# Will this change to a Trainium2 kernel pass its check?

The kernel runs 3 model parts in a row (cnx2, whispe, mpt1b) on the 8 cores of one Trainium2 chip. It is written with Tile and Bass and kept as a source tree under src/, which a build step joins into one file. The check builds it, runs it in the instruction-level simulator with the race detector on, and compares the outputs with a reference. The source before the change passes.

## The change

~~~diff
--- a/src/cnx2/conv.py
+++ b/src/cnx2/conv.py
@@ -14,7 +14,7 @@
             marks = {}
             for j in range(TAPS):
                 out, tap = t["diag"][:, k * TAPS + j, :], t["cols1"][:, COL_TAPS + j * 8 + k:COL_TAPS + j * 8 + k + 1]
-                if j < 4:
+                if j < 4 - k % 2:
                     marks[0] = dve.mark(nc.vector.tensor_scalar_mul(out, ident[:], tap))
                 elif j < 6:
                     marks[1] = act.mark(nc.scalar.activation(out, ident[:], ACT.Copy, scale=tap))
@@ -28,7 +28,7 @@
             ps = bank[:]
             for k in range(4):
                 at = (4 * half + k) * 128
-                m = nc.tensor.matmul(ps[:, k * WINDOW:(k + 1) * WINDOW], t["xw"][:, at:at + 128], t["move"][:, :], start=True, stop=True)
+                m = nc.tensor.matmul(ps[:, k * WINDOW:(k + 1) * WINDOW], t["xw"][:, at:at + 128], t["move"][:124, :], start=True, stop=True)
             m = pe.mark(m)
             lane, copy = ((act, nc.scalar.copy), (dve, nc.vector.tensor_copy))[half]
             lane.wait(m)
--- a/src/cnx2/plan.py
+++ b/src/cnx2/plan.py
@@ -9,7 +9,7 @@
     "xT0": ("s1", 0, [128, 4, 102], BF), "xT1": ("s1", 832, [128, 4, 102], BF), "z1": ("s1", 1664, [96, 1024], BF),
     "hs1a": ("s1", 3712, [128, 4, 96], BF), "hs1b": ("s1", 4480, [128, 4, 96], BF),
     "xr1": ("s1", 5248, [96, 1024], BF), "ls1": ("s1", 7296, [128, 1024], BF),
-    "rows1": ("s1", 9344, [72, 128], BF), "move": ("s1", 9600, [124, 102], BF), "move32": ("s1", 11040, [124, 102], F32),
+    "rows1": ("s1", 9344, [72, 128], BF), "move": ("s1", 9600, [128, 102], BF), "move32": ("s1", 11040, [128, 102], F32),
     "junk1": ("s1", 9856, [128, 384], BF),
     "st1": ("s1", 10624, [96, 2, 6], F32), "mv1": ("s1", 10688, [96, 2], F32), "rs1": ("s1", 10720, [96, 1], F32),
     "nm1": ("s1", 10752, [96, 1], F32), "sq1": ("s1", 10784, [128, 8], F32), "size1": ("s1", 10816, [128, 4], F32),
--- a/src/common/consts.py
+++ b/src/common/consts.py
@@ -16,8 +16,8 @@
     "brows": ("const", 4576, [128, 1024], BF), "power": ("const", 6624, [128, 2], F32),
 }
 def window_table():
-    r, i, j = np.arange(8)[:, None, None], np.arange(124)[None, :, None], np.arange(102)[None, None, :]
-    return (92 * r + i == 96 * r - 3 + j).astype(np.float32)
+    r, i, j = np.arange(8)[:, None, None], np.arange(128)[None, :, None], np.arange(102)[None, None, :]
+    return ((92 * r + i == 96 * r - 3 + j) & (i < 124)).astype(np.float32)
 def identities(nc, t):
     make_identity(nc, t["ident"][:])
     nc.vector.memset(t["ones"][:], 1.0)
--- a/src/common/warm.py
+++ b/src/common/warm.py
@@ -1,7 +1,7 @@
-def warm(g, n, bank, data):
+def warm(g, n, bank, data, by="ident"):
     t, L, nc = g.t, g.lanes, g.nc
     with L.section(f"warm{L.pe.n}") as done:
         for i in range(n):
-            m = nc.tensor.matmul(bank[:], t["ident"][:], data[:, 0, :512], start=True, stop=True)
-        done(L.pe.mark(m), t["ident"], data, bank)
+            m = nc.tensor.matmul(bank[:], t[by][:], data[:, :512] if len(data.shape) == 2 else data[:, 0, :512], start=True, stop=True)
+        done(L.pe.mark(m), t[by], data, bank)
 
--- a/src/schedule.py
+++ b/src/schedule.py
@@ -28,7 +28,9 @@
     nc, t, st = g.nc, g.t, g.stream
     st.issue("load.window", load1.window(g))
     st.issue("load.vectors1", load1.vectors(g), queue=nc.scalar)
+    act_table(g, ACT.Gelu_apprx_tanh)
     consts.identities(nc, t)
+    warm(g, 8, g.banks[5], t["brows"], by="ones")
     st.issue("load.up1", load1.up_weights(g))
     g.K, g.V = load3.cache(g, "K"), load3.cache(g, "V")
     g.wo2, g.mlp2, g.w3 = load2.out_weights(g), load2.mlp(g), load3.weights(g)
@@ -41,7 +43,7 @@
         flip(g, c, (b[3 + c % 2 * 2], b[4 + c % 2 * 2]))
     columns(g, "2", t["rows2"], config2.N_COLS, b[7], t["cols2"])
     warm(g, 4, b[7], t["wup1a"])
-    st.issue("load.down1", load1.down_weights(g) + g.K[3:5] + load1.residual(g) + load2.qkv_weights(g) + g.wo2[:1], after=[t["h1b"]])
+    st.issue("load.down1", load1.down_weights(g) + g.K[3:5] + load1.residual(g) + load2.qkv_weights(g), after=[t["h1b"]])
     consts.selections(g.nc, t)
     fold(g)
     up(g)
@@ -55,7 +57,7 @@
         down(g, c)
         send(g, c)
     down(g, 3)
-    st.issue("load.V1", g.V[1:2], after=[t["yr12"]])
+    st.issue("load.V1", g.V[1:2] + g.wo2[:1], after=[t["yr12"]])
     merge(g, False)
 def enter_whispe(g):
     t, b, st = g.t, g.banks, g.stream
@@ -71,12 +73,12 @@
     warm(g, 6, b[7], t["wdn1"])
     st.issue("load.o2", g.wo2[1:] + g.mlp2[:1] + load3.vectors(g), after=[t["h2b"]])
     qkv(g)
-    g.root.collect("y0", t["y0"], 4)
 def first_rows(g):
     t, b, st = g.t, g.banks, g.stream
     scores, biggest, soft, weigh, value, keep = (
         (lambda q, f=f: f(g, q)) for f in (attend.scores, attend.biggest, attend.soft, attend.weigh, attend.value, attend.keep))
     scores(0), biggest(0), soft(0), scores(1), scores(2), weigh(0), biggest(1), value(0), keep(0)
+    g.root.collect("y0", t["y0"], 4)
     st.issue("load.w3", g.mlp2[1:] + g.w3, after=[t["rmixA"]])
     soft(1), biggest(2), scores(3)
     for q in range(1, 7):
@@ -91,19 +93,18 @@
             keep(q - 2)
         if q == 4:
             oproj(g, True, b[0])
+    pair_norm(g, "_A", b[0][:], t["zA"], b[0], config2.EPS, keep=t["x2A"])
     act_table(g, ACT.Gelu_apprx_tanh)
-    pair_norm(g, "_A", b[0][:], t["zA"], b[0], config2.EPS, keep=t["x2A"])
     weigh(7), value(6), keep(5)
     to_channels(g, "whispe.chanA", t["zA"], (b[0], b[3]), (t["hAa"], t["hAb"]), (t["cols2"], config2.COL_GM), config2.COL_BM)
     value(7), keep(6), keep(7)
     mlp_first.up_down(g, b[0], b[2:4])
-    merge(g, True)
     columns(g, "3", t["rows3"], 16, b[3], t["cols3"])
     qkv3.slope_bias(g)
     clear_weights(g)
+    oproj(g, False, b[4])
     mlp_first.owned(g, b[0])
     st.issue("load.V", g.V[2:] + load3.out_weights(g), after=[t["rsA"]])
-    oproj(g, False, b[4])
     pair_norm(g, "_B", b[4][:], t["zB"], b[4], config2.EPS, keep=t["x2B"])
     to_channels(g, "whispe.chanB", t["zB"], b[5:7], (t["hsBa"], t["hsBb"]), (t["cols2"], config2.COL_GM), config2.COL_BM)
     for c in "ab":
@@ -112,29 +113,30 @@
 def next_token(g):
     t, b = g.t, g.banks
     pair_norm(g, "_3", t["y1A"][:], t["z3"], t["y1A"], config3.EPS)
-    act_table(g, ACT.Exp)
     qkv3.channels(g, b[1:3])
     qkv3.qkv(g, b[0], b[3])
-    scores(g, b[1], b[2])
-    mix(g, b[0], b[3], b[6])
-    g.root.collect("y0B", t["y0B"], 4)
-    act_table(g, ACT.Gelu_apprx_tanh)
     mlp.up(g, 0, b[4])
     mlp.up(g, 1, b[5])
-    out3.residual(g, b[1:3])
+    act_table(g, ACT.Exp)
+    scores(g, b[1], b[2])
+    act_table(g, ACT.Gelu_apprx_tanh)
+    mlp.up(g, 2, b[4])
+    mix(g, b[0], b[3], b[6])
+    mlp.up(g, 3, b[5])
+    mlp.down(g, 0, (b[2], b[4]))
+    mlp.down(g, 1, (b[5], b[7]))
+    out3.residual(g, (b[1], b[3]))
     out3.project(g, b[0])
-    mlp.up(g, 2, b[4])
-    mlp.up(g, 3, b[5])
+    mlp.down(g, 2, (b[2], b[4]))
+    mlp.down(g, 3, (b[5], b[7]))
+    out3.finish(g)
+    merge(g, True)
+    g.root.collect("y0B", t["y0B"], 4)
     g.root.store("y0", g.outs[0])
-    g.root.store("y0B", g.outs[0])
-    out3.finish(g)
-    mlp.down(g, 0, b[3:5])
-    mlp.down(g, 1, b[5:7])
-    mlp.down(g, 2, b[3:5])
-    mlp.down(g, 3, b[5:7])
     for c in range(2):
         mlp.total(g, c, b[c])
         g.root.store(f"y1{c}", g.outs[1])
+    g.root.store("y0B", g.outs[0])
 def act_table(g, func):
     with g.lanes.section(f"table.{func.name}"):
         g.lanes.act.mark(g.nc.scalar.preload_act_table(func))
--- a/src/whispe/attend.py
+++ b/src/whispe/attend.py
@@ -54,7 +54,7 @@
         dst = t["mixT"][:, 4 * (q % 2):4 * (q % 2) + 4, q // 2, :]
         done(L.dve.mark(nc.vector.tensor_scalar(dst, out[:, :64].rearrange("p (r i) -> p r i", i=16), bias, None, ALU.add)), t["mixT"], out, t["cols2"])
     if q == 0:
-        g.ex.gather(t["rmixA"][:], t["mixA"][:], "R p q -> S p R q")
+        g.ex.gather(t["rmixA"][:], t["mixA"][:], "R p q -> S p R q", alone=True)
     if q == 7:
         g.ex.scatter(t["rmix"][:], t["mixT"][:].rearrange("p s t i -> p (s t i)"), "R p (S c) -> S p R c")
 
~~~

## Review

The diff widens tiles move and move32 in src/cnx2/plan.py from 124 to 128 partitions and keeps their offsets 9600 and 11040, beside rows1 and junk1. This look, which follows from that hunk, asks what else lies in slot s1 near those bytes and how the plan's entries are written.

~~~text
$ cat -n src/cnx2/plan.py | sed -n '1,60p'
1	from src.cnx2.config import CHUNKS
2	from src.common.consts import BF, F32
3	PLAN = {
4	    "wup1a": ("wa", 0, [128, 4, 512], BF), "wup1b": ("wa", 4096, [128, 4, 512], BF), "wdn1": ("wa", 8192, [128, 4, 1024], BF),
5	    "xw": ("hd", 0, [124, 1024], BF), "hid1a": ("hd", 2048, [128, 4, 384], BF), "hid1b": ("hd", 5120, [128, 4, 384], BF),
6	    "diag": ("d", 0, [128, 56, 128], BF),
7	    **{f"{n}1{c}": (region, 2048 * tiles[0], [128, len(tiles), 1024], BF) for n, region in (("yp", "d"), ("yr", "yr")) for c, tiles in enumerate(CHUNKS)},
8	    "h1a": ("h1", 0, [128, 8, 4, 96], BF), "h1b": ("h1", 6144, [128, 8, 4, 96], BF),
9	    "xT0": ("s1", 0, [128, 4, 102], BF), "xT1": ("s1", 832, [128, 4, 102], BF), "z1": ("s1", 1664, [96, 1024], BF),
10	    "hs1a": ("s1", 3712, [128, 4, 96], BF), "hs1b": ("s1", 4480, [128, 4, 96], BF),
11	    "xr1": ("s1", 5248, [96, 1024], BF), "ls1": ("s1", 7296, [128, 1024], BF),
12	    "rows1": ("s1", 9344, [72, 128], BF), "move": ("s1", 9600, [124, 102], BF), "move32": ("s1", 11040, [124, 102], F32),
13	    "junk1": ("s1", 9856, [128, 384], BF),
14	    "st1": ("s1", 10624, [96, 2, 6], F32), "mv1": ("s1", 10688, [96, 2], F32), "rs1": ("s1", 10720, [96, 1], F32),
15	    "nm1": ("s1", 10752, [96, 1], F32), "sq1": ("s1", 10784, [128, 8], F32), "size1": ("s1", 10816, [128, 4], F32),
16	    "part1": ("s1", 10848, [128, 1], F32), "allp1": ("s1", 10880, [128, 8], F32), "tot1": ("s1", 10912, [128, 4], F32),
17	    "inv1": ("s1", 10944, [128, 1], F32), "sc1": ("s1", 10976, [128, 4], F32), "gs1": ("s1", 11008, [128, 4], F32),
18	    "y0": ("s2", 0, [128, 512], BF), "y0B": ("s2", 1024, [64, 512], BF),
19	}
20	ARRIVALS = ("h1a", "h1b", "allp1", "yr10", "yr11", "yr12", "yr13")
~~~

In src/cnx2/plan.py, move fills s1 bytes 9600 to 9804 (102 values of 2 bytes) and move32 11040 to 11448; junk1 starts at 9856, so these columns stay apart within s1. Following the diff's names, this look asks who writes and reads brows, ones, move, move32, window_table and the slot s1.

~~~text
$ grep -rnE 'brows|"ones"|"move|window_table|"s1"|load\.window|warm\(|"s2"' src
src/mpt1b/mix.py:23:        dve.wait(pe.mark(nc.tensor.matmul(b_d[:, :128], t["ones"][:], t["D3"][:], start=True, stop=True)))
src/mpt1b/mix.py:30:        done(m, *caches, pT, t["ones"], t["D3"], t["ident"], b_p, b_d, b_m)
src/mpt1b/plan.py:10:    "z3": ("s1", 0, [128, 512], BF),
src/mpt1b/plan.py:11:    "h3la": ("s1", 1024, [128, 4, 64], BF), "h3lb": ("s1", 1536, [128, 4, 64], BF), "h3ha": ("s1", 2048, [128, 4, 64], BF), "h3hb": ("s1", 2560, [128, 4, 64], BF),
src/mpt1b/plan.py:12:    "qT3": ("s1", 3072, [128, 128], BF), "prod3": ("s1", 3328, [128, 128], F32), "vT3": ("s1", 3840, [128, 128], F32),
src/mpt1b/plan.py:13:    "S3": ("s1", 4352, [128, 128], F32), "T3": ("s1", 4864, [128, 129], F32), "P3": ("s1", 5408, [128, 128], BF),
src/mpt1b/plan.py:14:    "D3": ("s1", 5920, [128, 128], BF), "mix3": ("s1", 6176, [128, 128], BF), "pT3": ("s1", 11584, [128, 2, 64, 2], BF),
src/mpt1b/plan.py:15:    "o3": ("s1", 6432, [128, 128], BF), "y1r": ("s1", 6944, [128, 1024], BF), "y2": ("s1", 8992, [128, 1024], BF),
src/mpt1b/plan.py:16:    "rows3": ("s1", 11264, [16, 128], BF), "mx3": ("s1", 11520, [128, 1], F32), "sm3": ("s1", 11552, [128, 1], F32),
src/main.py:32:            pid=nc.sync.partition_id(), moves=nc.inline_tensor(consts.window_table(), name="moves"),
src/cnx2/merge.py:11:            nc.tensor.matmul(out, t["pick"][:, 0, :rows], t["brows"][:, cols], start=False, stop=False)
src/cnx2/merge.py:17:        done(m, bank, t["ident"], t["xr1"], t["pick"], t["brows"], t["sel"], *(t[f"yr1{c}"] for c in chunks))
src/cnx2/plan.py:9:    "xT0": ("s1", 0, [128, 4, 102], BF), "xT1": ("s1", 832, [128, 4, 102], BF), "z1": ("s1", 1664, [96, 1024], BF),
src/cnx2/plan.py:10:    "hs1a": ("s1", 3712, [128, 4, 96], BF), "hs1b": ("s1", 4480, [128, 4, 96], BF),
src/cnx2/plan.py:11:    "xr1": ("s1", 5248, [96, 1024], BF), "ls1": ("s1", 7296, [128, 1024], BF),
src/cnx2/plan.py:12:    "rows1": ("s1", 9344, [72, 128], BF), "move": ("s1", 9600, [124, 102], BF), "move32": ("s1", 11040, [124, 102], F32),
src/cnx2/plan.py:13:    "junk1": ("s1", 9856, [128, 384], BF),
src/cnx2/plan.py:14:    "st1": ("s1", 10624, [96, 2, 6], F32), "mv1": ("s1", 10688, [96, 2], F32), "rs1": ("s1", 10720, [96, 1], F32),
src/cnx2/plan.py:15:    "nm1": ("s1", 10752, [96, 1], F32), "sq1": ("s1", 10784, [128, 8], F32), "size1": ("s1", 10816, [128, 4], F32),
src/cnx2/plan.py:16:    "part1": ("s1", 10848, [128, 1], F32), "allp1": ("s1", 10880, [128, 8], F32), "tot1": ("s1", 10912, [128, 4], F32),
src/cnx2/plan.py:17:    "inv1": ("s1", 10944, [128, 1], F32), "sc1": ("s1", 10976, [128, 4], F32), "gs1": ("s1", 11008, [128, 4], F32),
src/cnx2/plan.py:18:    "y0": ("s2", 0, [128, 512], BF), "y0B": ("s2", 1024, [64, 512], BF),
src/cnx2/conv.py:25:        pe.wait(dve.mark(nc.vector.tensor_copy(t["move"][:, :], t["move32"][:, :])))
src/cnx2/conv.py:31:                m = nc.tensor.matmul(ps[:, k * WINDOW:(k + 1) * WINDOW], t["xw"][:, at:at + 128], t["move"][:, :], start=True, stop=True)
src/cnx2/conv.py:44:        done((pe, pe.n), ident, t["diag"], t["xw"], t["move"], t["rows1"], b[0], b[6], b[7])
src/cnx2/conv.py:46:        done((dve, dve.n), ident, t["cols1"], t["diag"], t["move"], t["move32"], t["xT1"], b[6], b[7])
src/cnx2/fold.py:6:        k = L.dve.mark(nc.vector.tensor_mul(t["brows"][0:1, :], t["brows"][0:1, :], t["ls1"][0:1, :]))
src/cnx2/fold.py:7:        done(k, t["wdn1"], t["brows"], t["ls1"])
src/cnx2/load.py:4:    return [(t["move32"], [(t["move32"][:, :], g.moves[bass.ds(pid, 1), :, :].rearrange("a i j -> (a i) j"))]),
src/schedule.py:29:    st.issue("load.window", load1.window(g))
src/schedule.py:43:    warm(g, 4, b[7], t["wup1a"])
src/schedule.py:71:    warm(g, 6, b[7], t["wdn1"])
src/common/warm.py:1:def warm(g, n, bank, data):
src/common/arena.py:14:    ("s1", 12544),
src/common/arena.py:15:    ("s2", 23808),
src/common/consts.py:10:    "ident": ("const", 0, [128, 128], BF), "ident32": ("const", 256, [128, 128], F32), "ones": ("const", 768, [128, 128], BF),
src/common/consts.py:16:    "brows": ("const", 4576, [128, 1024], BF), "power": ("const", 6624, [128, 2], F32),
src/common/consts.py:18:def window_table():
src/common/consts.py:23:    nc.vector.memset(t["ones"][:], 1.0)
src/common/consts.py:26:    nc.vector.memset(t["brows"][:], 0.0)
(62 lines in all)
~~~

Those lines put xr1 at s1 5248 to 7296, while src/mpt1b/plan.py places P3, D3, mix3 and o3 from 5408 on in s1; merge lists xr1 in its done call at src/cnx2/merge.py:17, and the diff moves merge(g, True) into next_token after out3.finish. Hazards named: overlap of xr1 with these tiles, warm reading brows early, gather with alone, gelu and bank order. What does merge read for the second part?

~~~text
$ cat -n src/cnx2/merge.py | sed -n '1,30p'
1	from src.cnx2.config import CHUNKS
2	def merge(g, rest):
3	    t, L, nc, b = g.t, g.lanes, g.nc, g.banks
4	    pe, act, dve, pool = L.all
5	    rows, at, chunks, bank = (32, 64, (3,), b[7]) if rest else (64, 0, (0, 1, 2), b[6])
6	    with L.section("cnx2.merge" + "B" * rest) as done:
7	        half = [(bank[rows * h:rows * h + rows, :], slice(512 * h, 512 * h + 512)) for h in range(2)]
8	        for out, cols in half:
9	            nc.tensor.matmul(out, t["ident"][:96, at:at + rows], t["xr1"][:, cols], start=True, stop=False)
10	        for out, cols in half:
11	            nc.tensor.matmul(out, t["pick"][:, 0, :rows], t["brows"][:, cols], start=False, stop=False)
12	        for c in chunks:
13	            for n, tile in enumerate(CHUNKS[c]):
14	                for out, cols in half:
15	                    mm = nc.tensor.matmul(out, t["sel"][:, tile, :rows], t[f"yr1{c}"][:, n, cols], start=False, stop=(tile in (3, 5)))
16	        m = pe.mark(mm)
17	        done(m, bank, t["ident"], t["xr1"], t["pick"], t["brows"], t["sel"], *(t[f"yr1{c}"] for c in chunks))
18	        if rest:
19	            act.wait(m)
20	            done(act.mark(nc.scalar.copy(t["y0B"][:], bank[:64, :])), bank, t["y0B"])
~~~

The plan lines showed shared s1 bytes but not how the sharing is policed. The grep pointed at src/common/arena.py:14 for the size of s1. This look asks whether two tiles that share bytes get an order from arena code, and whether that order could make a cycle or leave a stale read.

~~~text
$ cat -n src/common/arena.py | sed -n '1,75p'
1	from concourse import mybir
2	SIZE = 212480
3	REGIONS, _at = {}, 0
4	for _name, _bytes in (
5	    ("const", 8192),
6	    ("wa", 16384),
7	    ("wb", 38912),
8	    ("ks", 32768),
9	    ("kt", 32768),
10	    ("d", 14336),
11	    ("h1", 12288),
12	    ("hd", 8192),
13	    ("yr", 12288),
14	    ("s1", 12544),
15	    ("s2", 23808),
16	):
17	    REGIONS[_name] = (_at, _bytes)
18	    _at += _bytes
19	assert _at <= SIZE, _at
20	class Arena:
21	    def __init__(self, nc, stack):
22	        self.nc = nc
23	        stack.enter_context(nc.sbuf_tensor("arena", [128, SIZE], mybir.dt.uint8))
24	        self.base = nc.sbuf_base - SIZE
25	        self.banks = [stack.enter_context(nc.psum_tensor(f"bank{i}", [128, 512], mybir.dt.float32)) for i in range(8)]
26	    def place(self, name, region, at, shape, dtype):
27	        size = mybir.dt.size(dtype)
28	        for n in shape[1:]:
29	            size *= n
30	        start, room = REGIONS[region]
31	        assert at % 32 == 0 and at + size <= room, (name, at, size, room)
32	        return self.nc.alloc_sbuf_tensor_at(name, shape, dtype, offset=self.base + start + at)
33	    def place_all(self, plan):
34	        return {n: self.place(n, *where) for n, where in plan.items()}
~~~

src/cnx2/merge.py:9 reads all 96 partitions of xr1 with rest True and yr13 at line 15; src/common/arena.py:26-34 places tiles by fixed offset and builds no order between overlapping names. Does src/mpt1b/plan.py, which the s1 grep listed, also reuse yr, and exactly which tiles cover xr1's bytes?

~~~text
$ cat -n src/mpt1b/plan.py | sed -n '1,40p'
1	from src.common.consts import BF, F32
2	from src.mpt1b.config import CHUNKS, PER
3	PLAN = {
4	    **{f"K{c}": ("ks", 4096 * c, [128, PER, 2, 128], BF) for c in range(CHUNKS)},
5	    **{f"V{c}": ("ks", 4096 * c, [128, PER, 2, 128], BF) for c in range(CHUNKS)},
6	    **{f"KT{c}": ("kt", 4096 * c, [128, PER, 2, 2, 64], BF) for c in range(CHUNKS)},
7	    "wq3": ("wa", 0, [128, 16, 256], BF), "wk3": ("wa", 8192, [128, 16, 256], BF), "wv3": ("d", 0, [128, 16, 256], BF),
8	    "wo3": ("yr", 0, [128, 16, 2, 128], BF),
9	    "rmix3": ("h1", 8192, [128, 8, 128], BF), "ry2": ("hd", 0, [128, 8, 128], BF),
10	    "z3": ("s1", 0, [128, 512], BF),
11	    "h3la": ("s1", 1024, [128, 4, 64], BF), "h3lb": ("s1", 1536, [128, 4, 64], BF), "h3ha": ("s1", 2048, [128, 4, 64], BF), "h3hb": ("s1", 2560, [128, 4, 64], BF),
12	    "qT3": ("s1", 3072, [128, 128], BF), "prod3": ("s1", 3328, [128, 128], F32), "vT3": ("s1", 3840, [128, 128], F32),
13	    "S3": ("s1", 4352, [128, 128], F32), "T3": ("s1", 4864, [128, 129], F32), "P3": ("s1", 5408, [128, 128], BF),
14	    "D3": ("s1", 5920, [128, 128], BF), "mix3": ("s1", 6176, [128, 128], BF), "pT3": ("s1", 11584, [128, 2, 64, 2], BF),
15	    "o3": ("s1", 6432, [128, 128], BF), "y1r": ("s1", 6944, [128, 1024], BF), "y2": ("s1", 8992, [128, 1024], BF),
16	    "rows3": ("s1", 11264, [16, 128], BF), "mx3": ("s1", 11520, [128, 1], F32), "sm3": ("s1", 11552, [128, 1], F32),
17	}
18	ARRIVALS = ("rmix3", "ry2")
~~~

wo3 fills yr 0 to 8192 (16 x 2 x 128 x 2 bytes), and P3 at 5408, D3 at 5920, mix3 at 6176, o3 at 6432 and y1r at 6944 all start inside xr1's 5248 to 7296, and y1r runs on to 8992. This look, following those names, asks which lines of src touch xr1, P3, D3, mix3, o3, y1r and y0B.

~~~text
$ grep -rnE '"(xr1|P3|D3|mix3|o3|y1r|y0B)"|def section|def overlap|def done|def collect|merge\(g' src
src/mpt1b/mix.py:15:                m = nc.tensor.transpose(ps[hp, 64 * q:64 * q + 64], t["P3"][hp, 64 * q:64 * q + 64], t["ident"][hp, hp])
src/mpt1b/mix.py:17:        done(m, t["P3"])
src/mpt1b/mix.py:23:        dve.wait(pe.mark(nc.tensor.matmul(b_d[:, :128], t["ones"][:], t["D3"][:], start=True, stop=True)))
src/mpt1b/mix.py:30:        done(m, *caches, pT, t["ones"], t["D3"], t["ident"], b_p, b_d, b_m)
src/mpt1b/mix.py:33:        done(dve.mark(nc.vector.tensor_tensor(by_head(t["mix3"][:]), by_head(t["vT3"][:]), b_m[:, :128].rearrange("p (b h) -> p h b", h=2), ALU.add)), t["mix3"], t["vT3"], b_d, b_m)
src/mpt1b/mix.py:34:    g.ex.gather(t["rmix3"][:], t["mix3"][:], "R p c -> S p R c")
src/mpt1b/plan.py:13:    "S3": ("s1", 4352, [128, 128], F32), "T3": ("s1", 4864, [128, 129], F32), "P3": ("s1", 5408, [128, 128], BF),
src/mpt1b/plan.py:14:    "D3": ("s1", 5920, [128, 128], BF), "mix3": ("s1", 6176, [128, 128], BF), "pT3": ("s1", 11584, [128, 2, 64, 2], BF),
src/mpt1b/plan.py:15:    "o3": ("s1", 6432, [128, 128], BF), "y1r": ("s1", 6944, [128, 1024], BF), "y2": ("s1", 8992, [128, 1024], BF),
src/mpt1b/scores.py:6:    S, T, P, D, mx, sm = (t[n] for n in ("S3", "T3", "P3", "D3", "mx3", "sm3"))
src/mpt1b/out.py:9:            done(act.mark(nc.scalar.copy(t["y1r"][:, 512 * h:512 * h + 512], banks[h][:])), t["y1r"], banks[h])
src/mpt1b/out.py:21:        done(dve.mark(nc.vector.tensor_copy(t["o3"][:], bank[:, :128])), t["o3"], bank)
src/mpt1b/out.py:22:    g.ex.gather(t["ry2"][:], t["o3"][:], "R p c -> S p R c")
src/mpt1b/out.py:29:            done(lane.mark(add(t["y2"][:, cols], t["ry2"][:, 4 * h:4 * h + 4, :].rearrange("p r c -> p (r c)"), t["y1r"][:, cols], ALU.add)), t["y2"], t["ry2"], t["y1r"])
src/cnx2/merge.py:2:def merge(g, rest):
src/cnx2/merge.py:9:            nc.tensor.matmul(out, t["ident"][:96, at:at + rows], t["xr1"][:, cols], start=True, stop=False)
src/cnx2/merge.py:17:        done(m, bank, t["ident"], t["xr1"], t["pick"], t["brows"], t["sel"], *(t[f"yr1{c}"] for c in chunks))
src/cnx2/merge.py:20:            done(act.mark(nc.scalar.copy(t["y0B"][:], bank[:64, :])), bank, t["y0B"])
src/cnx2/plan.py:11:    "xr1": ("s1", 5248, [96, 1024], BF), "ls1": ("s1", 7296, [128, 1024], BF),
src/cnx2/plan.py:18:    "y0": ("s2", 0, [128, 512], BF), "y0B": ("s2", 1024, [64, 512], BF),
src/cnx2/load.py:22:    return [(t["xr1"], [(t["xr1"][16 * k:16 * k + 16, :], own[k]) for k in range(6)])]
src/schedule.py:59:    merge(g, False)
src/schedule.py:100:    merge(g, True)
src/schedule.py:120:    g.root.collect("y0B", t["y0B"], 4)
src/schedule.py:129:    g.root.store("y0B", g.outs[0])
src/common/order.py:24:    def section(self, name):
src/common/order.py:26:        def done(mark, *tensors):
src/common/root.py:4:PARTS = {"y0": (0, 4, (0, 64)), "y0B": (512, 2, (0, 32)), "y10": (0, 2, (0, 64)), "y11": (256, 2, (32, 96))}
src/common/root.py:15:    def collect(self, name, src, engines):
~~~

out.py:9 writes y1r, out.py:21 writes o3, mix.py:33 writes mix3, and scores.py:6 takes P3 and D3; the xr1 load is load.py:22. The grep pointed at section and done in src/common/order.py:24-26. Does a section order itself by tile, byte or only by program position, so that a late reader of xr1 is caught?

~~~text
$ cat -n src/common/order.py | sed -n '1,75p'
1	from contextlib import contextmanager
2	class Lane:
3	    def __init__(self, tc, engine, name):
4	        self.engine, self.sem, self.n, self.base = engine, tc.alloc_semaphore(name), 0, 0
5	    def mark(self, inst):
6	        inst.then_inc(self.sem, 1)
7	        self.n += 1
8	        return self, self.n
9	    def wait(self, *marks):
10	        need = {}
11	        for lane, n in marks:
12	            need[lane] = max(n, need.get(lane, 0))
13	        for lane, n in need.items():
14	            if n > lane.base:
15	                self.engine.wait_ge(lane.sem, n - lane.base)
16	class Lanes:
17	    def __init__(self, tc):
18	        nc = tc.nc
19	        self.tc = tc
20	        self.pe, self.act, self.dve, self.pool = (
21	            Lane(tc, e, n) for e, n in ((nc.tensor, "pe"), (nc.scalar, "act"), (nc.vector, "dve"), (nc.gpsimd, "pool")))
22	        self.all = (self.pe, self.act, self.dve, self.pool)
23	    @contextmanager
24	    def section(self, name):
25	        table = {}
26	        def done(mark, *tensors):
27	            lane, n = mark
28	            table.setdefault((lane.sem, n - lane.base), []).extend(t[:] for t in tensors)
29	        with self.tc.tile_critical(name=name, done=table):
30	            yield done
31	            for lane in self.all:
32	                if lane.n > lane.base:
33	                    table.setdefault((lane.sem, lane.n - lane.base), [])
34	        for lane in self.all:
35	            lane.base = lane.n
~~~

order.py:26-35 hands each section's tiles to tile_critical and adds no byte check of its own, so these lines did not show whether a stale read is caught. This look asks where lib defines tile_critical and any report of a read of memory that another tensor has since written.

~~~text
$ grep -rnE 'tile_critical|[Uu]ninit|[Uu]nwritten|stale|overwritten|another tensor|last_writer|shadow|clobber' lib/concourse
(library or docs, not printed)
~~~

The grep pointed at lib/concourse/tile_rust.pyi:474, where Tile's state holds a shadow memory, and at line 849, the definition of tile_critical. This look follows the call in order.py:29 and asks what Tile orders and rejects when a body reads bytes last written under another tensor's name.

~~~text
$ cat -n lib/concourse/tile_rust.pyi | sed -n '845,915p'
(library or docs, not printed)
~~~

The stub printed only the signature of tile_critical with done, so those lines did not show how a read under a foreign name is judged. Following src/mpt1b/scores.py:6 from the name grep, this look asks where P3 and D3 are written, and over which partitions, ahead of the moved merge.

~~~text
$ cat -n src/mpt1b/scores.py | sed -n '1,50p'
1	from src.common.consts import ACT, ALU, AX
2	from src.mpt1b.config import PAST, PER, SCALE
3	def scores(g, b_s, b_t):
4	    t, L, nc = g.t, g.lanes, g.nc
5	    pe, act, dve, pool = L.all
6	    S, T, P, D, mx, sm = (t[n] for n in ("S3", "T3", "P3", "D3", "mx3", "sm3"))
7	    caches = [t[f"KT{c}"] for c in range(8)]
8	    with L.section("mpt1b.scores") as done:
9	        for h in range(2):
10	            for s in range(64):
11	                c = h * 64 + s
12	                m = nc.tensor.matmul(b_s[:, c:c + 1], caches[s // PER][:, s % PER, h, :, :].rearrange("p q s -> p (q s)"), t["qT3"][:, c:c + 1], start=True, stop=True)
13	        dve.wait(pe.mark(m))
14	        for h in range(2):
15	            c = slice(h * 64, h * 64 + 64)
16	            m = dve.mark(nc.vector.tensor_scalar(S[:, c], b_s[:, c], SCALE, t["bias3"][:, h:h + 1], ALU.mult, ALU.add))
17	        nc.tensor.matmul(b_t[:, PAST:PAST + 1], t["prod3"][:], t["ones32"][:, 0:1], start=True, stop=True)
18	        pe.wait(m)
19	        m = pe.mark(nc.tensor.transpose(b_t[:, :PAST], S[:], t["ident32"][:]))
20	        done(m, *caches, t["qT3"], t["prod3"], t["ones32"], t["ident32"], S, b_s, b_t)
21	        dve.wait(m)
22	        act.wait(dve.mark(nc.vector.reduce_max(mx[:], b_t[:, :PAST + 1], axis=AX.X, negate=True)))
23	        m = act.mark(nc.scalar.activation(T[:], b_t[:, :PAST + 1], ACT.Exp, bias=mx[:, 0:1], accum_out=sm[:]))
24	        done(m, T, mx, sm, b_t)
25	        dve.wait(m)
26	        dve.wait(dve.mark(nc.vector.reciprocal(sm[:], sm[:])))
27	        done(dve.mark(nc.vector.tensor_scalar_mul(P[:], T[:, :PAST], sm[:, 0:1])), P, S, b_s, t["bias3"])
28	        done(dve.mark(nc.vector.tensor_scalar(D[:], t["ident"][:], T[:, PAST:PAST + 1], sm[:, 0:1], ALU.mult, ALU.mult)), D, T, mx, sm, b_t, t["ident"])
~~~

scores.py:27-28 write all of P3 and D3 on DVE, so xr1's bytes 5408 to 5664 and 5920 to 6176 are overwritten before the moved merge. That closes xr1 as firing. Still open are gather's new alone argument at src/whispe/attend.py and the collect counts: where is alone taken, and how do increments and waits divide by it?

~~~text
$ grep -rnE 'alone|def (gather|scatter|preload_act_table|issue)|g\.ex\.|wait_ge|clear' src
src/mpt1b/mix.py:3:def clear_weights(g):
src/mpt1b/mix.py:4:    with g.lanes.section("mpt1b.clear") as done:
src/mpt1b/mix.py:34:    g.ex.gather(t["rmix3"][:], t["mix3"][:], "R p c -> S p R c")
src/mpt1b/out.py:22:    g.ex.gather(t["ry2"][:], t["o3"][:], "R p c -> S p R c")
src/cnx2/down.py:21:    g.ex.scatter(g.t[f"yr1{c}"][:], g.t[f"yp1{c}"][:], "R (S i) t c -> S (R i) t c", sizes={"i": 16})
src/cnx2/norm.py:37:    g.ex.gather(t["h1a"][:], t["hs1a"][:], "R p k c -> S p R k c")
src/cnx2/norm.py:38:    g.ex.gather(t["h1b"][:], t["hs1b"][:], "R p k c -> S p R k c")
src/cnx2/grn.py:14:    g.ex.gather(t["allp1"][:], part[:], "R p c -> S p (R c)")
src/schedule.py:16:from src.mpt1b.mix import clear_weights, mix
src/schedule.py:65:        g.ex.gather(t["h2" + c][:], t["hs2" + c][:], "R p k c -> S p k R c", alone=(c == "b"))
src/schedule.py:67:        g.ex.gather(t["yA"][:, h, :], t["y0"][64 * h:64 * h + 16, :], "R i c -> S (R i) c")
src/schedule.py:103:    clear_weights(g)
src/schedule.py:110:        g.ex.gather(t["hm" + c][:], t["hsB" + c][:], "R p k c -> S p R k c")
src/common/stream.py:10:    def issue(self, name, loads, after=(), queue=None):
src/common/order.py:15:                self.engine.wait_ge(lane.sem, n - lane.base)
src/common/root.py:16:        cc, sem, (_, tiles, starts) = self.g.ex.cc, self.g.ex.slot(), PARTS[name]
src/common/exchange.py:8:    def _send(self, dst, src, alone=False, **how):
src/common/exchange.py:11:        self.cc.wait_inc(sem, inc, acquire=[dst], block_collective=alone)
src/common/exchange.py:12:    def gather(self, dst, src, pattern, sizes=None, alone=False):
src/common/exchange.py:13:        self._send(dst, src, alone, repeat=pattern, sizes=sizes)
src/common/exchange.py:14:    def scatter(self, dst, src, pattern, sizes=None):
src/whispe/mlp.py:30:        g.ex.scatter(t["yr2" + c][:], yp[:], "R (S i) t c -> S (R i) t c", sizes={"i": 16})
src/whispe/mlp_first.py:24:        g.ex.scatter(t["rypA" + c][:], t["ypA" + c][:], "R (h S i) c -> S (R h i) c", sizes={"h": 2, "i": 8})
src/whispe/mlp_first.py:37:    g.ex.gather(t["rsA"][:], t["sA"][:], "R (h i) c -> S (h R i) c", sizes={"h": 2})
src/whispe/attend.py:57:        g.ex.gather(t["rmixA"][:], t["mixA"][:], "R p q -> S p R q")
src/whispe/attend.py:59:        g.ex.scatter(t["rmix"][:], t["mixT"][:].rearrange("p s t i -> p (s t i)"), "R p (S c) -> S p R c")
~~~

src/common/exchange.py:8-13 pass alone as block_collective, and src/schedule.py:65 already sets it; how that call blocks is still open. src/common/root.py:16 takes its slot from g.ex. Both collects move in the diff, so which semaphore does each collect and store wait on, and can another increment meet that wait?

~~~text
$ cat -n src/common/root.py | sed -n '1,45p'
1	from concourse import mybir
2	from concourse.replica_groups import get_cc_xor_peer_info
3	from src.common.consts import BF
4	PARTS = {"y0": (0, 4, (0, 64)), "y0B": (512, 2, (0, 32)), "y10": (0, 2, (0, 64)), "y11": (256, 2, (32, 96))}
5	def few(mask, n):
6	    bits = [1 << b for b in range(16) if mask >> b & 1][:n]
7	    assert len(bits) == n, (mask, n)
8	    return sum(bits)
9	class Root:
10	    def __init__(self, g):
11	        self.g = g
12	        self.bufs = {n: g.nc.dram_tensor(f"root_{n}", [128 * tiles, 1024], BF) for n, (_, tiles, _) in PARTS.items()}
13	    def arrivals(self):
14	        return [b[:, :] for b in self.bufs.values()]
15	    def collect(self, name, src, engines):
16	        cc, sem, (_, tiles, starts) = self.g.ex.cc, self.g.ex.slot(), PARTS[name]
17	        places = self.bufs[name][:, :].rearrange("(t r i) (h c) -> r h t i c", r=8, i=16, h=2)
18	        for arm in self.g.tc.SwitchCoreId([mybir.EngineType.Pool, mybir.EngineType.SP], n=128):
19	            rank = arm.logical % 8
20	            if rank == 0:
21	                for h in range(2):
22	                    for k in range(tiles):
23	                        at = starts[h] + 16 * k
24	                        self.g.nc.sync.dma_start(out=places[0, h, k], in_=src[at:at + 16, :])
25	                cc.wait_inc(sem, 14 * engines, acquire=[self.bufs[name][:, :]])
26	            else:
27	                to = get_cc_xor_peer_info(arm.logical, rank, node_id_4=arm.node_id_4)
28	                for h in range(2):
29	                    cc.remote_dma(places[rank, h], src[starts[h]:starts[h] + 16 * tiles, :], remote_sem=sem, pid=to.peer_pid, routing_id=to.peer_routing_id, dma_engine_mask=few(to.peer_dma_mask, engines))
30	    def store(self, name, out):
31	        first, tiles, _ = PARTS[name]
32	        for arm in self.g.tc.SwitchCoreId([mybir.EngineType.SP], n=128):
33	            if arm.logical % 8 == 0:
34	                self.g.nc.sync.dma_start(out=out[first:first + 128 * tiles, :], in_=self.bufs[name][:, :])
~~~

src/common/root.py:16-25 show a collect taking a slot and rank 0 waiting for 14 x engines on it; slot reuse and block_collective were not read, so both remain open. The firing hazard is xr1, whose bytes P3, D3, mix3, o3 and y1r take before merge(g, True). Does the check report that foreign read first?

## Verdict

1. The diff moves merge(g, True) from before next_token to after out3.finish. It also widens move, reshapes the warm-up, reorders collects and MLP parts, and sets alone on one gather.
2. Before, src/cnx2/merge.py:9 read xr1 ahead of the mpt1b writes that share its bytes. src/common/arena.py:26-34 places tiles by fixed offset and keeps no lifetime.
3. xr1 holds s1 bytes 5248 to 7296 (src/cnx2/plan.py:11). src/mpt1b/plan.py:13-15 puts P3 at 5408, D3 at 5920, mix3 at 6176, o3 at 6432 and y1r at 6944.
4. In the new order, src/mpt1b/scores.py:27-28 writes P3 and D3, mix.py:33 mix3, out.py:9 y1r and out.py:21 o3, before the moved merge. merge.py:9 then multiplies those bytes as xr1, so y0B receives another tensor's data. This fires.
5. yr13 is likely untouched: wo3 fills yr bytes 0 to 8192 (mpt1b/plan.py:8), but CHUNKS of cnx2 was not read.
6. move ends at 9804 before junk1 at 9856, and the matmul still uses 124 rows.
7. Open: block_collective (exchange.py:11), slot reuse (root.py:16), bank reuse, the stream order of wo2, and the early warm on brows. They weigh less than item 4. The check likely reports a bad read, with wrong values the nearest alternative.

Forecast: bad read.

## The check

~~~text
tile_stack_cnx2_whispe_mpt1b.py: 37 modules, 1164 lines
E   concourse.bass_interp.WorkerFailure: Worker process crashed during simulation: 1 (exit code 1), 2 (exit code 1), 3 (exit code 1), 4 (exit code 1), 5 (exit code 1), 6 (exit code 1), 8 (exit code 1)
E   Worker 1 raised RuntimeError: Attempt to read data for sbuf tensor timed_kernel/xr1_137 (id: 50) accessed memory that's potentially conflicting with
E     - timed_kernel/T3_260 (debug: Some(OpDebugInfo(OpDebugInfoData { op_name: None, tensorizer_id: None, filename: Some("tile_stack_cnx2_whispe_mpt1b.py"), lineno: Some(35), bass_funcname: Some("common_arena__Arena.place"), kernel_name: Some("test_tile_stack_cnx2_whispe_mpt1b:timed_kernel"), 
E     - timed_kernel/P3_261 (debug: Some(OpDebugInfo(OpDebugInfoData { op_name: None, tensorizer_id: None, filename: Some("tile_stack_cnx2_whispe_mpt1b.py"), lineno: Some(35), bass_funcname: Some("common_arena__Arena.place"), kernel_name: Some("test_tile_stack_cnx2_whispe_mpt1b:timed_kernel"), 
E     - timed_kernel/D3_262 (debug: Some(OpDebugInfo(OpDebugInfoData { op_name: None, tensorizer_id: None, filename: Some("tile_stack_cnx2_whispe_mpt1b.py"), lineno: Some(35), bass_funcname: Some("common_arena__Arena.place"), kernel_name: Some("test_tile_stack_cnx2_whispe_mpt1b:timed_kernel"), 
E     - timed_kernel/mix3_263 (debug: Some(OpDebugInfo(OpDebugInfoData { op_name: None, tensorizer_id: None, filename: Some("tile_stack_cnx2_whispe_mpt1b.py"), lineno: Some(35), bass_funcname: Some("common_arena__Arena.place"), kernel_name: Some("test_tile_stack_cnx2_whispe_mpt1b:timed_kernel"), 
E    [len(self.mem_ids) = 183]
E   caused by RuntimeError: in instruction I-2937: OpDebugInfo(OpDebugInfoData { op_name: None, tensorizer_id: None, filename: Some("tile_stack_cnx2_whispe_mpt1b.py"), lineno: Some(340), bass_funcname: Some("cnx2_merge__merge"), kernel_name: Some("test_tile_stack_cnx2_whispe_mpt1b:timed_kernel"), 
E   (The other workers' errors are in this exception's `raised`, and on stderr.)
1 failed
~~~

## Finding the cause

The check reports a read through xr1 in merge, naming T3, P3, D3 and mix3; T3 also reaches past xr1's start (4864 plus 129 x 4 is 5380). Following the slot s2, where y0B lies at 1024, does src/whispe/plan.py put anything in s1 or s2 that a merge before scores, or a moved xr1, would meet?

~~~text
$ cat -n src/whispe/plan.py | sed -n '1,60p'
1	from src.common.consts import BF, F32
2	from src.common.norm import stats_plan
3	PLAN = {
4	    "wqkv2": ("wb", 0, [128, 3, 8, 128], BF), "wo2a": ("wb", 6144, [128, 4, 1024], BF), "wo2b": ("wb", 14336, [128, 4, 1024], BF),
5	    "wup2": ("wb", 22528, [128, 8, 512], BF), "wdn2": ("wb", 30720, [128, 4, 1024], BF),
6	    "yp2a": ("wb", 6144, [128, 2, 1024], BF), "yp2b": ("wb", 10240, [128, 2, 1024], BF),
7	    "yr2a": ("wb", 14336, [128, 2, 1024], BF), "yr2b": ("wb", 18432, [128, 2, 1024], BF),
8	    "h2a": ("h1", 0, [128, 4, 8, 64], BF), "h2b": ("h1", 4096, [128, 4, 8, 64], BF),
9	    "hma": ("h1", 0, [128, 8, 4, 64], BF), "hmb": ("h1", 4096, [128, 8, 4, 64], BF),
10	    "yA": ("h1", 8192, [128, 2, 512], BF), "rmixA": ("h1", 10240, [128, 8, 64], BF), "rmix": ("h1", 11264, [128, 8, 64], BF),
11	    "rypAa": ("hd", 4096, [128, 256], BF), "rypAb": ("hd", 4608, [128, 256], BF), "rsA": ("hd", 5120, [128, 512], BF),
12	    "hid2": ("d", 8192, [128, 4, 512], BF),
13	    "rows2": ("s1", 12288, [48, 128], BF),
14	    "z2": ("s2", 2048, [128, 512], BF), "zA": ("s2", 3072, [128, 512], BF), "zB": ("s2", 2048, [128, 512], BF),
15	    "hs2a": ("s2", 4096, [128, 4, 64], BF), "hs2b": ("s2", 4608, [128, 4, 64], BF),
16	    "qT": ("s2", 5120, [128, 512], BF), "kT": ("s2", 6144, [128, 512], BF), "v2": ("s2", 7168, [128, 4, 128], BF),
17	    "P0": ("s2", 8192, [128, 512], BF), "P1": ("s2", 9216, [128, 512], BF),
18	    "PT0": ("s2", 10240, [128, 4, 128], BF), "PT1": ("s2", 11264, [128, 4, 128], BF),
19	    "mixA": ("s2", 12288, [128, 64], BF), "mixT": ("s2", 12416, [128, 8, 4, 16], BF), "x2A": ("s2", 13440, [128, 512], F32),
20	    "hAa": ("s2", 15488, [128, 4, 64], BF), "hAb": ("s2", 16000, [128, 4, 64], BF), "hidA": ("s2", 16512, [128, 4, 64], BF),
21	    "ypAa": ("s2", 17024, [128, 256], BF), "ypAb": ("s2", 17536, [128, 256], BF), "sA": ("s2", 17024, [16, 512], BF), "y1A": ("s2", 18048, [128, 512], BF),
22	    "x2B": ("s2", 19072, [128, 512], F32), "hsBa": ("s2", 21120, [128, 4, 64], BF), "hsBb": ("s2", 21632, [128, 4, 64], BF),
23	    "y10": ("s2", 22144, [128, 512], BF), "y11": ("s2", 2048, [128, 512], BF),
24	    **{n: (*where, F32) for n, where in stats_plan(("_2", "_A", "_3", "_B"), "s2", 23168).items()},
25	    **{n: ("s2", 23680 + 32 * i, [128, 1], F32) for i, n in enumerate(("mx0", "mx1", "sm0", "sm1"))},
26	}
27	ARRIVALS = ("h2a", "h2b", "hma", "hmb", "yA", "rmixA", "rmix", "rypAa", "rypAb", "rsA", "yr2a", "yr2b")
~~~

s2 bytes 1024 to 2048 belong to y0B alone among the printed plans, and whispe's rows2 starts at s1 12288, so neither plan blocks a merge just ahead of scores. merge.py:11-15 also read pick, sel and brows. Does any tile in src/common/consts.py overlap those within const?

~~~text
$ cat -n src/common/consts.py | sed -n '1,50p'
1	import numpy as np
2	from concourse import mybir
3	from concourse.masks import make_identity
4	BF = mybir.dt.bfloat16
5	F32 = mybir.dt.float32
6	ALU = mybir.AluOpType
7	ACT = mybir.ActivationFunctionType
8	AX = mybir.AxisListType
9	PLAN = {
10	    "ident": ("const", 0, [128, 128], BF), "ident32": ("const", 256, [128, 128], F32), "ones": ("const", 768, [128, 128], BF),
11	    "mean4096": ("const", 1024, [128, 128], F32), "pick": ("const", 1536, [128, 4, 64], BF),
12	    "sel": ("const", 2560, [128, 6, 64], BF), "eps": ("const", 3328, [128, 2], F32),     "selrow": ("const", 3392, [128, 2, 128], BF), "ones32": ("const", 3904, [128, 1], F32), "row32": ("const", 6656, [1, 128], F32),
13	    "halves": ("const", 7200, [128, 2, 16], BF), "mod16": ("const", 7296, [128, 16], F32), "eps8": ("const", 7360, [1, 8], F32),
14	    "cols1": ("const", 3936, [128, 72], F32), "cols2": ("const", 4224, [128, 48], F32), "cols3": ("const", 4416, [128, 16], F32),
15	    "bias3": ("const", 4480, [128, 2], F32), "dist3": ("const", 4512, [128, 1], F32), "slope3": ("const", 4544, [128, 2], BF),
16	    "brows": ("const", 4576, [128, 1024], BF), "power": ("const", 6624, [128, 2], F32),
17	}
18	def window_table():
19	    r, i, j = np.arange(8)[:, None, None], np.arange(128)[None, :, None], np.arange(102)[None, None, :]
20	    return ((92 * r + i == 96 * r - 3 + j) & (i < 124)).astype(np.float32)
21	def identities(nc, t):
22	    make_identity(nc, t["ident"][:])
23	    nc.vector.memset(t["ones"][:], 1.0)
24	    nc.vector.memset(t["power"][:, 0:1], -0.5)
25	    nc.vector.memset(t["power"][:, 1:2], 0.5)
26	    nc.vector.memset(t["brows"][:], 0.0)
27	def selections(nc, t):
28	    v, ident, sel, selrow = nc.vector, t["ident"], t["sel"], t["selrow"]
29	    v.memset(t["mean4096"][:], 1.0 / 4096)
30	    v.memset(t["row32"][:], 1.0)
31	    v.memset(t["eps8"][:], 0.0)
32	    v.memset(t["eps8"][:, 0:1], 1e-6)
33	    v.memset(t["pick"][:], 0.0)
34	    for r in range(4):
35	        v.memset(t["pick"][32 * r:32 * r + 1, r, :], 1.0)
36	    v.memset(t["halves"][:], 0.0)
37	    for h in range(2):
38	        v.memset(t["halves"][64:65, h, 8 * h:8 * h + 8], 1.0)
39	    v.memset(sel[:], 0.0)
40	    v.reduce_sum(t["mod16"][:], ident[:].rearrange("p (g i) -> p i g", i=16), axis=AX.X)
41	    for g in range(6):
42	        v.tensor_copy(sel[:, g, 16 * (g % 4):16 * (g % 4) + 16], t["mod16"][:])
43	    v.memset(t["ones32"][:], 1.0)
44	    v.tensor_copy(t["ident32"][:], ident[:])
45	    v.memset(selrow[:], 0.0)
46	    for h in range(2):
47	        for q in range(2):
48	            v.tensor_copy(selrow[64 * h:64 * h + 64, h, 64 * q:64 * q + 64], ident[64 * h:64 * h + 64, 64 * h:64 * h + 64])
~~~

The whispe plan settled y0B's bytes, and the const plan is read for pick, sel and brows. src/mpt1b/plan.py:8 gives wo3 bytes 0 to 8192 of yr while merge.py:12-15 reads yr13. Where do CHUNKS in the configs put yr13's first byte, and which other plan entries name yr?

~~~text
$ grep -rnE 'CHUNKS =|\("yr", |\("const", |"yr"\)' src
src/mpt1b/config.py:4:CHUNKS = 8
src/mpt1b/plan.py:8:    "wo3": ("yr", 0, [128, 16, 2, 128], BF),
src/cnx2/config.py:6:CHUNKS = ((0, 1), (2,), (3,), (4, 5))
src/cnx2/plan.py:7:    **{f"{n}1{c}": (region, 2048 * tiles[0], [128, len(tiles), 1024], BF) for n, region in (("yp", "d"), ("yr", "yr")) for c, tiles in enumerate(CHUNKS)},
src/common/arena.py:5:    ("const", 8192),
src/common/arena.py:13:    ("yr", 12288),
src/common/consts.py:10:    "ident": ("const", 0, [128, 128], BF), "ident32": ("const", 256, [128, 128], F32), "ones": ("const", 768, [128, 128], BF),
src/common/consts.py:11:    "mean4096": ("const", 1024, [128, 128], F32), "pick": ("const", 1536, [128, 4, 64], BF),
src/common/consts.py:12:    "sel": ("const", 2560, [128, 6, 64], BF), "eps": ("const", 3328, [128, 2], F32),     "selrow": ("const", 3392, [128, 2, 128], BF), "ones32": ("const", 3904, [128, 1], F32), "row32": ("const", 6656, [1, 128], F32),
src/common/consts.py:13:    "halves": ("const", 7200, [128, 2, 16], BF), "mod16": ("const", 7296, [128, 16], F32), "eps8": ("const", 7360, [1, 8], F32),
src/common/consts.py:14:    "cols1": ("const", 3936, [128, 72], F32), "cols2": ("const", 4224, [128, 48], F32), "cols3": ("const", 4416, [128, 16], F32),
src/common/consts.py:15:    "bias3": ("const", 4480, [128, 2], F32), "dist3": ("const", 4512, [128, 1], F32), "slope3": ("const", 4544, [128, 2], BF),
src/common/consts.py:16:    "brows": ("const", 4576, [128, 1024], BF), "power": ("const", 6624, [128, 2], F32),
~~~

yr13 begins at 4 x 2048 = 8192, exactly where wo3 ends, and pick at 1536 to 2048, sel at 2560 to 3328 and brows at 4576 to 6624 meet no other const entry. How does the changed src/schedule.py now order next_token, and which line precedes scores' first write into xr1's bytes?

~~~text
$ cat -n src/schedule.py | sed -n '90,145p'
90	        if q < 5:
91	            scores(q + 3)
92	        if q > 2:
93	            keep(q - 2)
94	        if q == 4:
95	            oproj(g, True, b[0])
96	    pair_norm(g, "_A", b[0][:], t["zA"], b[0], config2.EPS, keep=t["x2A"])
97	    act_table(g, ACT.Gelu_apprx_tanh)
98	    weigh(7), value(6), keep(5)
99	    to_channels(g, "whispe.chanA", t["zA"], (b[0], b[3]), (t["hAa"], t["hAb"]), (t["cols2"], config2.COL_GM), config2.COL_BM)
100	    value(7), keep(6), keep(7)
101	    mlp_first.up_down(g, b[0], b[2:4])
102	    columns(g, "3", t["rows3"], 16, b[3], t["cols3"])
103	    qkv3.slope_bias(g)
104	    clear_weights(g)
105	    oproj(g, False, b[4])
106	    mlp_first.owned(g, b[0])
107	    st.issue("load.V", g.V[2:] + load3.out_weights(g), after=[t["rsA"]])
108	    pair_norm(g, "_B", b[4][:], t["zB"], b[4], config2.EPS, keep=t["x2B"])
109	    to_channels(g, "whispe.chanB", t["zB"], b[5:7], (t["hsBa"], t["hsBb"]), (t["cols2"], config2.COL_GM), config2.COL_BM)
110	    for c in "ab":
111	        g.ex.gather(t["hm" + c][:], t["hsB" + c][:], "R p k c -> S p R k c")
112	    mlp_first.total(g)
113	def next_token(g):
114	    t, b = g.t, g.banks
115	    pair_norm(g, "_3", t["y1A"][:], t["z3"], t["y1A"], config3.EPS)
116	    qkv3.channels(g, b[1:3])
117	    qkv3.qkv(g, b[0], b[3])
118	    mlp.up(g, 0, b[4])
119	    mlp.up(g, 1, b[5])
120	    act_table(g, ACT.Exp)
121	    scores(g, b[1], b[2])
122	    act_table(g, ACT.Gelu_apprx_tanh)
123	    mlp.up(g, 2, b[4])
124	    mix(g, b[0], b[3], b[6])
125	    mlp.up(g, 3, b[5])
126	    mlp.down(g, 0, (b[2], b[4]))
127	    mlp.down(g, 1, (b[5], b[7]))
128	    out3.residual(g, (b[1], b[3]))
129	    out3.project(g, b[0])
130	    mlp.down(g, 2, (b[2], b[4]))
131	    mlp.down(g, 3, (b[5], b[7]))
132	    out3.finish(g)
133	    merge(g, True)
134	    g.root.collect("y0B", t["y0B"], 4)
135	    g.root.store("y0", g.outs[0])
136	    for c in range(2):
137	        mlp.total(g, c, b[c])
138	        g.root.store(f"y1{c}", g.outs[1])
139	    g.root.store("y0B", g.outs[0])
140	def act_table(g, func):
141	    with g.lanes.section(f"table.{func.name}"):
142	        g.lanes.act.mark(g.nc.scalar.preload_act_table(func))
~~~

With next_token's order printed, qkv3 and the mlp code ahead of scores are still unknown. The pieces src/mpt1b and src/whispe/mlp.py from the earlier greps are searched for banks and tiles: does anything before scores write T3, P3 or another s1 tile over xr1?

~~~text
$ grep -rnE '"(z3|h3|qT3|prod3|vT3|T3|S3|pT3|rows3|hid2|cols3)|b\[7\]|banks\[7\]|"h3l"|"h3h"' src
src/mpt1b/mix.py:5:        done(g.lanes.pool.mark(g.nc.gpsimd.memset(g.t["pT3"][:], 0.0)), g.t["pT3"])
src/mpt1b/mix.py:9:    caches, pT = [t[f"V{c}"] for c in range(8)], t["pT3"]
src/mpt1b/mix.py:24:        m_new = dve.mark(nc.vector.tensor_tensor(t["vT3"][:], t["vT3"][:], b_d[:, :128], ALU.mult))
src/mpt1b/mix.py:33:        done(dve.mark(nc.vector.tensor_tensor(by_head(t["mix3"][:]), by_head(t["vT3"][:]), b_m[:, :128].rearrange("p (b h) -> p h b", h=2), ALU.add)), t["mix3"], t["vT3"], b_d, b_m)
src/mpt1b/plan.py:10:    "z3": ("s1", 0, [128, 512], BF),
src/mpt1b/plan.py:11:    "h3la": ("s1", 1024, [128, 4, 64], BF), "h3lb": ("s1", 1536, [128, 4, 64], BF), "h3ha": ("s1", 2048, [128, 4, 64], BF), "h3hb": ("s1", 2560, [128, 4, 64], BF),
src/mpt1b/plan.py:12:    "qT3": ("s1", 3072, [128, 128], BF), "prod3": ("s1", 3328, [128, 128], F32), "vT3": ("s1", 3840, [128, 128], F32),
src/mpt1b/plan.py:13:    "S3": ("s1", 4352, [128, 128], F32), "T3": ("s1", 4864, [128, 129], F32), "P3": ("s1", 5408, [128, 128], BF),
src/mpt1b/plan.py:14:    "D3": ("s1", 5920, [128, 128], BF), "mix3": ("s1", 6176, [128, 128], BF), "pT3": ("s1", 11584, [128, 2, 64, 2], BF),
src/mpt1b/plan.py:16:    "rows3": ("s1", 11264, [16, 128], BF), "mx3": ("s1", 11520, [128, 1], F32), "sm3": ("s1", 11552, [128, 1], F32),
src/mpt1b/scores.py:6:    S, T, P, D, mx, sm = (t[n] for n in ("S3", "T3", "P3", "D3", "mx3", "sm3"))
src/mpt1b/scores.py:12:                m = nc.tensor.matmul(b_s[:, c:c + 1], caches[s // PER][:, s % PER, h, :, :].rearrange("p q s -> p (q s)"), t["qT3"][:, c:c + 1], start=True, stop=True)
src/mpt1b/scores.py:17:        nc.tensor.matmul(b_t[:, PAST:PAST + 1], t["prod3"][:], t["ones32"][:, 0:1], start=True, stop=True)
src/mpt1b/scores.py:20:        done(m, *caches, t["qT3"], t["prod3"], t["ones32"], t["ident32"], S, b_s, b_t)
src/mpt1b/load.py:19:    return [(t["rows3"], [(t["rows3"][:], ins["mpt1b_g_a"][:].rearrange("(k c) -> k c", c=128))]),
src/mpt1b/qkv.py:12:    cols = t["cols3"]
src/mpt1b/qkv.py:18:                m = nc.tensor.transpose(ps[:, j * 128:(j + 1) * 128], t["z3"][:, at:at + 128], t["ident"][:])
src/mpt1b/qkv.py:21:                out = t["h3" + s + "ab"[c]]
src/mpt1b/qkv.py:27:        done((pe, pe.n), t["z3"], t["ident"], *banks)
src/mpt1b/qkv.py:38:                    src = t["h3" + "lh"[x // 8] + "ab"[kk // 4]][:, kk % 4, :]
src/mpt1b/qkv.py:42:        dve.wait(dve.mark(nc.vector.tensor_copy(t["qT3"][:], b_qk[:, 0:128])))
src/mpt1b/qkv.py:43:        dve.mark(nc.vector.scalar_tensor_tensor(t["prod3"][:], b_qk[:, 128:256], SCALE, t["qT3"][:], ALU.mult, ALU.mult))
src/mpt1b/qkv.py:44:        act.mark(nc.scalar.copy(t["vT3"][:], b_v[:, 0:128]))
src/mpt1b/qkv.py:45:        done((pe, pe.n), *(t[n] for n in ("wq3", "wk3", "wv3", "h3la", "h3lb", "h3ha", "h3hb")), b_qk, b_v)
src/mpt1b/qkv.py:46:        done((dve, dve.n), t["qT3"], t["prod3"], b_qk)
src/mpt1b/qkv.py:47:        done((act, act.n), t["vT3"], b_v)
src/cnx2/grn.py:18:    inv, sc, bank = t["inv1"], t["sc1"], b[7]
src/cnx2/merge.py:5:    rows, at, chunks, bank = (32, 64, (3,), b[7]) if rest else (64, 0, (0, 1, 2), b[6])
src/cnx2/conv.py:8:        cols_ps = b[7][:].bitcast(BF)
src/cnx2/conv.py:44:        done((pe, pe.n), ident, t["diag"], t["xw"], t["move"], t["rows1"], b[0], b[6], b[7])
src/cnx2/conv.py:46:        done((dve, dve.n), ident, t["cols1"], t["diag"], t["move"], t["move32"], t["xT1"], b[6], b[7])
src/schedule.py:44:    columns(g, "2", t["rows2"], config2.N_COLS, b[7], t["cols2"])
src/schedule.py:45:    warm(g, 4, b[7], t["wup1a"])
src/schedule.py:73:    warm(g, 6, b[7], t["wdn1"])
src/schedule.py:102:    columns(g, "3", t["rows3"], 16, b[3], t["cols3"])
src/schedule.py:115:    pair_norm(g, "_3", t["y1A"][:], t["z3"], t["y1A"], config3.EPS)
src/schedule.py:127:    mlp.down(g, 1, (b[5], b[7]))
src/schedule.py:131:    mlp.down(g, 3, (b[5], b[7]))
src/common/consts.py:14:    "cols1": ("const", 3936, [128, 72], F32), "cols2": ("const", 4224, [128, 48], F32), "cols3": ("const", 4416, [128, 16], F32),
src/whispe/mlp.py:12:        out, src = t["hid2"][:, m, :].rearrange("p (m r i) -> p r m i", r=8, i=16), bank[:].rearrange("p (r m i) -> p r m i", r=8, i=16)
(44 lines in all)
~~~

Those lines showed qkv.py:42-44 writing qT3, prod3 and vT3, which end at s1 byte 4352, below xr1's 5248, and merge's bank 7 reused by mlp.down at src/schedule.py:127. The patch moves merge(g, True) ahead of scores. Does the check still see a foreign read?

The message names a read through xr1 in cnx2_merge__merge that meets bytes of T3, P3, D3 and mix3. src/cnx2/plan.py:11 places xr1 at s1 5248 to 7296. src/mpt1b/plan.py:13-15 places T3 at 4864 to 5380 (129 values of 4 bytes), and P3, D3, mix3, o3 and y1r at 5408, 5920, 6176, 6432 and 6944. The change moved merge(g, True) to src/schedule.py:133, behind scores, mix, out3.residual and out3.project. By then src/mpt1b/scores.py:23-28, mix.py:33, out.py:9 and out.py:21 have written those bytes, so merge.py:9 reads foreign data as the residual rows. The arena keeps no lifetimes. The merge therefore has to stand ahead of scores, whose line 23 is the first of these writes, and can stay behind qkv3 and two mlp.up parts.

~~~diff
--- a/src/schedule.py
+++ b/src/schedule.py
@@ -117,6 +117,7 @@
     qkv3.qkv(g, b[0], b[3])
     mlp.up(g, 0, b[4])
     mlp.up(g, 1, b[5])
+    merge(g, True)
     act_table(g, ACT.Exp)
     scores(g, b[1], b[2])
     act_table(g, ACT.Gelu_apprx_tanh)
@@ -130,7 +131,6 @@
     mlp.down(g, 2, (b[2], b[4]))
     mlp.down(g, 3, (b[5], b[7]))
     out3.finish(g)
-    merge(g, True)
     g.root.collect("y0B", t["y0B"], 4)
     g.root.store("y0", g.outs[0])
     for c in range(2):
~~~

The kernel likely passes: merge reads xr1 before scores writes T3, yr13 lies past wo3 in yr, y0B keeps s2 1024 to 2048 until its collect, and bank 7 is copied out before mlp.down uses it. The collect slots and the alone flag were not fully read and remain the main risk.

~~~text
tile_stack_cnx2_whispe_mpt1b.py: 37 modules, 1164 lines
Relative error of output 0 in the simulator: 2.859e-03
Relative error of output 1 in the simulator: 4.534e-03
Relative error of output 2 in the simulator: 5.890e-03
1 passed
~~~

The fix was run again with one part left out at a time (lines of the changed kernel):
- src/schedule.py:120: needed; without it: E   concourse.bass_interp.WorkerFailure: Worker process crashed during simulation: 2 (exit code 1), 3 (exit code 1), 5 (exit code 1), 6 (exit code 1), 7 (exit code 1), 8 (exit code 1)
- src/schedule.py:133: needed; without it: E   concourse.bass_interp.WorkerFailure: Worker process crashed during simulation: 1 (exit code 1), 2 (exit code 1), 4 (exit code 1), 5 (exit code 1), 6 (exit code 1), 7 (exit code 1), 8 (exit code 1)

## Why

The change moved merge(g, True) in src/schedule.py behind scores, mix, out3.residual and out3.project. src/cnx2/merge.py:9 reads tile xr1, at bytes 5248 to 7296 of region s1, while src/mpt1b/plan.py:13-15 places T3, P3, D3, mix3, o3 and y1r over parts of that range. The changed kernel's run stopped in cnx2_merge__merge on a read of xr1, naming T3, P3, D3 and mix3. With that call moved ahead of scores and the rest of the change kept, the run passed; the runs do not isolate the single tiles, and the message names neither o3 nor y1r. To carry away: merge(g, True) failed where it read xr1 after mpt1b tiles sharing its bytes had been written, and held where it stood before scores, the first of their writers.

Read before the verdict: src/cnx2/plan.py:1-60, src/cnx2/merge.py:1-30, src/common/arena.py:1-75, src/mpt1b/plan.py:1-40, src/common/order.py:1-75, lib/concourse/tile_rust.pyi:845-915, src/mpt1b/scores.py:1-50, src/common/root.py:1-45.
